# Will this change to a Trainium2 kernel pass its check?

The kernel runs 3 model parts in a row (gemma, jetmoe, whisper) on the 8 cores of one Trainium2 chip. It is written with Tile and Bass and kept as a source tree under src/, which a build step joins into one file. The check builds it, runs it in the instruction-level simulator with the race detector on, and compares the outputs with a reference. The source before the change passes.

## The change

~~~diff
--- a/src/schedule.py
+++ b/src/schedule.py
@@ -45,7 +45,7 @@
     jetmoe.load_routed(j, 3)
 def jetmoe_to_whisper(j, w):
     head, tail = whisper.prepare(w), jetmoe.combine(j)
-    play((head, 1), (tail, 1), (head, 1), (tail, 1), (head, 1), tail, head)
+    play((head, 1), (tail, 1), (head, 1), (tail, 1), lambda: head.send(j.handed_on), tail, head)
     jetmoe.fallback(j)
     whisper.connect(w, jetmoe.handed(j))
     jetmoe.open_root(j)
--- a/src/whisper/loads.py
+++ b/src/whisper/loads.py
@@ -30,12 +30,15 @@
     w_o = [([k.w_oO], [(k.w_oO[:, 0::2], wo[0:128]), (k.w_oO[:, 1::2], wo[192:320])])]
     w_o += [([k.w_oC], [(k.w_oC[:].rearrange("p q c -> p (q c)"), mid)])]
     w_cq = (k.w_cq, runs(ins["w_cq"], NK))
-    k.stream.load("whisper_k", [*first, *(whole(*load) for load in (mem(0), *halves(k.w_ck, wck)))])
+    k.stream.load("whisper_vectors", first)
     k.qkv_loads = [whole(w, runs(ins["w_" + s], NK)) for w, s in zip(k.w_qkv, "qkv")]
+    k.k_loads = [whole(*load) for load in (mem(0), *halves(k.w_ck, wck))]
     k.frame_loads = [whole(*mem(f)) for f in range(1, 4)] + w_o
     k.frame_loads += [whole(*load) for load in (mem(4), mem(5), w_cq, *halves(k.w_cv, wcv))] + rest
 def load_qkv(k, after):
     k.stream.load("whisper_qkv", k.qkv_loads, after=after)
+def load_k(k, after):
+    k.stream.load("whisper_k", k.k_loads, after=after)
 def load_frames(k, after):
     k.stream.load("whisper_frames", k.frame_loads, after=after, flight=IN_FLIGHT)
 def load_late(k):
--- a/src/whisper/order.py
+++ b/src/whisper/order.py
@@ -14,7 +14,7 @@
 from src.whisper.cross_query import (
     cross_q, cross_q_products, cross_q_tiles, cross_qc_tile, fold_cq, spread_cq, swap_cq,
 )
-from src.whisper.loads import load_early, load_frames, load_last, load_late, load_qkv
+from src.whisper.loads import load_early, load_frames, load_k, load_last, load_late, load_qkv
 from src.whisper.mlp import exchange_partials, final_residual, fold_up, gather_output, mlp, reduce_columns
 from src.whisper.plan import core_registers, remote_tiles
 from src.whisper.project import co_projection, o_projection, residual, residual_columns
@@ -46,10 +46,9 @@
     qkv_bias(k)
     load_qkv(k, after=keep_warm(k, 5, 7))
     k.ex = Exchange(k.net, [tile[:] for tile in k.remote], sends=20, lanes=1, tally=True)
-    yield
+    handed_on = yield
+    load_k(k, handed_on)
     k.ex.everyone(k.hello[:], k.second[:], repeat="R p q -> S (R p) q")
-    k.background.run("T00 T01 k_bias K00 K01")
-    k.background.settle()
     yield
     k.ex.settle()
 def connect(k, handed):
@@ -64,7 +63,7 @@
     out = residual_columns(k)
     warm(5, 4)
     ln1_transpose(k)
-    run("T10 T11")
+    run("T00 T01 k_bias")
     project_qkv(k, 0)
     project_qkv(k, 1)
     out()
@@ -74,11 +73,11 @@
     drip(k)
     project_qkv(k, 2)
     self_transposes(k)
-    run("T20 K10")
+    run("K00 K01")
     self_scores(k, 0)
     self_scores(k, 1)
     evacuate_v(k)
-    run("K11 M0 T21")
+    run("T10 T11 T20")
     warm(1, 0)
     self_softmax(k, 0)
     self_softmax(k, 1)
@@ -87,12 +86,12 @@
     self_mix(k, (0, 1))
     gather_mixO(k)
     drip(k)
-    run("T30 K20 K21")
+    run("K10 K11 M0 T21")
     self_transposes_c(k)
-    run("T31 T40")
+    run("T30")
     self_scores(k, 2)
     self_softmax(k, 2)
-    run("K30")
+    run("K20")
     self_mix_transpose(k, (2,))
     warm(1, 0)
     self_mix(k, (2,))
@@ -102,12 +101,12 @@
     run = k.background.run
     row_tables(k)
     late_constants(k)
-    run("own K31")
+    run("own T31 K21 T40")
     k.background.settle()
     k.res1 = residual(k, k.xb, 4, 0, "res1")
     o_projection(k, lambda: run("T41 M2"), lambda: run("norms"))
     drip(k)
-    run("K40 T50 T51 K41 K50 K51 M4 v_bias")
+    run("K30 K31 K40 T50 T51 K41 K50 K51 M4 v_bias")
     fold_cq(k)
 def value(k, f):
     k.background.run("V%d0 V%d1" % (f, f))
~~~

## Review

The change moves the whisper_k load behind a handed_on value and moves background pieces T, K between run calls. What do the lines of src/whisper/order.py show about the order of prepare?

~~~text
$ cat -n src/whisper/order.py | sed -n '1,80p'
1	from functools import partial
2	from src.common.arena import Space
3	from src.common.base import F32
4	from src.common.exchange import Exchange
5	from src.common.matmul import keep_warm, make_zeros
6	from src.common.plan import KV_BANKS_BESIDE_SCORES, WHISPER, WHISPER_BANKS
7	from src.common.program import Layer
8	from src.common.steps import Background
9	from src.whisper.config import D, T
10	from src.whisper.cross_attn import (
11	    cross_mix, cross_norm, cross_out, cross_scores, cross_softmax, cross_spread, cross_transpose, gather_cmix,
12	)
13	from src.whisper.cross_kv import conflicts, kv_units, swap_k, swap_v
14	from src.whisper.cross_query import (
15	    cross_q, cross_q_products, cross_q_tiles, cross_qc_tile, fold_cq, spread_cq, swap_cq,
16	)
17	from src.whisper.loads import load_early, load_frames, load_last, load_late, load_qkv
18	from src.whisper.mlp import exchange_partials, final_residual, fold_up, gather_output, mlp, reduce_columns
19	from src.whisper.plan import core_registers, remote_tiles
20	from src.whisper.project import co_projection, o_projection, residual, residual_columns
21	from src.whisper.self_attn import (
22	    evacuate_qk, evacuate_v, gather_mixC, gather_mixO, ln1_normalize, ln1_transpose, project_qkv, self_mix,
23	    self_mix_transpose, self_scores, self_softmax, self_transposes, self_transposes_c, swap_c,
24	)
25	from src.whisper.vectors import constants, feature_columns, late_constants, more_constants, qkv_bias, row_tables
26	class Whisper(Layer):
27	    def __init__(self, program):
28	        super().__init__(program, "whisper", Space(program.arena, "whisper", WHISPER, WHISPER_BANKS))
29	        self.mark = {}
30	        self.oT = None
31	        self.drips = []
32	def drip(k, n=1):
33	    for _ in range(min(n, len(k.drips))):
34	        k.drips.pop(0)()
35	def prepare(k):
36	    k.remote = remote_tiles(k)
37	    load_early(k)
38	    yield
39	    k.nc.scalar.preload_act_table_set("natural_log_exp_and_others")
40	    make_zeros(k, "first")
41	    core_registers(k)
42	    constants(k)
43	    k.background = Background(k, kv_units(k), conflicts)
44	    k.lnA, out = feature_columns(k, k.rowsA, "early", "lnA", "columns", F32)
45	    out()
46	    qkv_bias(k)
47	    load_qkv(k, after=keep_warm(k, 5, 7))
48	    k.ex = Exchange(k.net, [tile[:] for tile in k.remote], sends=20, lanes=1, tally=True)
49	    yield
50	    k.ex.everyone(k.hello[:], k.second[:], repeat="R p q -> S (R p) q")
51	    k.background.run("T00 T01 k_bias K00 K01")
52	    k.background.settle()
53	    yield
54	    k.ex.settle()
55	def connect(k, handed):
56	    (x,) = handed.columns(D)
57	    k.x = x[0:T, :]
58	    k.nc.scalar.preload_act_table_set("natural_log_exp_and_others")
59	def self_attention(k):
60	    run, warm = k.background.run, partial(keep_warm, k)
61	    ln1_normalize(k)
62	    load_frames(k, after=k.mark["x"])
63	    load_late(k)
64	    out = residual_columns(k)
65	    warm(5, 4)
66	    ln1_transpose(k)
67	    run("T10 T11")
68	    project_qkv(k, 0)
69	    project_qkv(k, 1)
70	    out()
71	    more_constants(k)
72	    evacuate_qk(k)
73	    swap_c(k)
74	    drip(k)
75	    project_qkv(k, 2)
76	    self_transposes(k)
77	    run("T20 K10")
78	    self_scores(k, 0)
79	    self_scores(k, 1)
80	    evacuate_v(k)
~~~

prepare in src/whisper/order.py has three yields, at lines 38, 49 and 53; the old code ran T00, T01, k_bias, K00, K01 and settled the background before the third. Which resumption delivers the sent value, by the lines of src/schedule.py?

~~~text
$ cat -n src/schedule.py | sed -n '1,80p'
1	from src.common.steps import play, run
2	from src.gemma import order as gemma
3	from src.jetmoe import order as jetmoe
4	from src.whisper import order as whisper
5	def run_layers(program):
6	    with program.tc.manual_schedule():
7	        g, j, w = gemma.Gemma(program), jetmoe.Jetmoe(program), whisper.Whisper(program)
8	        gemma.attention(g)
9	        gemma.first_group(g)
10	        gemma_to_jetmoe(g, j)
11	        jetmoe.before_routed(j)
12	        jetmoe.routed(j)
13	        jetmoe_to_whisper(j, w)
14	        whisper.self_attention(w)
15	        whisper.self_output(w)
16	        whisper.cross_attention(w)
17	        whisper.cross_mixing(w)
18	        whisper.cross_output(w, stores=lambda: jetmoe.collected(j))
19	def gemma_to_jetmoe(g, j):
20	    mlp, tail = gemma.other_groups(g), gemma.output(g, first=jetmoe.D)
21	    run(mlp, 1)
22	    jetmoe.begin(j)
23	    run(mlp)
24	    jetmoe.route(j, 0)
25	    run(tail, 1)
26	    jetmoe.prefetch(j, after=g.hidden_sent)
27	    jetmoe.receive(j, gemma.handed(g))
28	    for t in range(3):
29	        run(tail, 1)
30	        if t == 0:
31	            jetmoe.load_routed(j, 1)
32	        else:
33	            jetmoe.route(j, t)
34	    run(tail, 1)
35	    jetmoe.tile_ahead(j, 0, between=lambda: run(tail, 1))
36	    jetmoe.tile_ahead(j, 1)
37	    run(tail, 1)
38	    jetmoe.load_routed(j, 2, after=g.last_sum)
39	    jetmoe.last_tiles(j)
40	    run(tail)
41	    jetmoe.connect(j)
42	    for t in range(4):
43	        gemma.store(g, t)
44	    jetmoe.load_shared_down(j)
45	    jetmoe.load_routed(j, 3)
46	def jetmoe_to_whisper(j, w):
47	    head, tail = whisper.prepare(w), jetmoe.combine(j)
48	    play((head, 1), (tail, 1), (head, 1), (tail, 1), (head, 1), tail, head)
49	    jetmoe.fallback(j)
50	    whisper.connect(w, jetmoe.handed(j))
51	    jetmoe.open_root(j)
52	    w.drips += jetmoe.collections(j)
~~~

The lines of schedule.py and order.py alone do not show how often head is resumed. How do play and Background in src/common/steps.py work, and does play catch the end of a generator reached inside a lambda?

~~~text
$ cat -n src/common/steps.py | sed -n '1,80p'
1	def run(steps, count=None):
2	    while count is None or count > 0:
3	        try:
4	            next(steps)
5	        except StopIteration:
6	            return
7	        if count is not None:
8	            count -= 1
9	def play(*steps):
10	    for step in steps:
11	        if callable(step):
12	            step()
13	        elif isinstance(step, tuple):
14	            run(*step)
15	        else:
16	            run(step)
17	class Background:
18	    def __init__(self, k, units, conflicts):
19	        self.k, self.units, self.conflicts = k, units, conflicts
20	        self.copy_out, self.pending, self.loads = None, "", []
21	    def run(self, names, load=1):
22	        for name in names.split():
23	            assert not (self.pending and self.conflicts(self.pending, name)), (self.pending, name)
24	            copy_out = self.units.pop(name)()
25	            self.settle()
26	            self.copy_out, self.pending = copy_out, name
27	            for _ in range(min(load, len(self.loads))):
28	                self.loads.pop(0)(self.k.last)
29	    def settle(self):
30	        if self.copy_out:
31	            self.copy_out()
32	        self.copy_out, self.pending = None, ""
33	    def load_rest(self, instruction):
34	        while self.loads:
35	            self.loads.pop(0)(instruction)
~~~

play calls a callable without catching StopIteration; two (head, 1) steps reach line 49, so the lambda that replaces the third sends into that yield and stops at line 53. Is handed_on set in combine by then, and what is it?

~~~text
$ cat -n src/jetmoe/order.py | sed -n '80,159p'
80	    hs = [shared_activate(k, 0)]
81	    shared_products(k, 1)
82	    slot_scales_prepare(k)
83	    slot_scales(k)
84	    hs.append(shared_activate(k, 1))
85	    evacuate_gathered(k, (ND - 1,))
86	    shared_products(k, 2)
87	    shared_turn(k, 0, hs[0])
88	    evacuate_gathered(k, range(0, 4))
89	    shared_turn(k, 1, hs[1])
90	    hs.append(shared_activate(k, 2))
91	    evacuate_gathered(k, range(4, BLOCKS_BEFORE))
92	    shared_products(k, 3)
93	    shared_turn(k, 2, hs[2])
94	def routed(k):
95	    p = k.pipe
96	    keep_own_rows(k)
97	    gate_section(k, p)
98	    sent = shared_gather_send(k)
99	    load_window_starts(k)
100	    up_start_section(k, p)
101	    for arrival in sent:
102	        k.ex.announce(arrival)
103	    up_section(k, p)
104	    down_section(k, p)
105	def combine(k):
106	    shared = shared_rows_exchange(k)
107	    rows = [send_rows(k, i) for i in range(len(BATCHES))]
108	    k.rows_sent = k.ex.last_send
109	    yield
110	    k.ex.announce(shared)
111	    for g in range(N_GROUPS):
112	        start_sums(k, g)
113	    for i, groups in enumerate(BATCHES):
114	        k.ex.announce(rows[i])
115	        for g in groups:
116	            finish_sums(k, g)
117	            copy_sums(k, g)
118	        hand_on(k, i)
119	    k.handed_on = k.ex.last_send
120	    yield
121	    k.ex.settle()
122	def fallback(k):
123	    flag = k.nc.values_load(k.flag[:], min_val=0, max_val=N_CORES * E + E)
124	    with k.tc.If(flag > 0, preferred_fallthrough_block=False):
125	        recompute_dense(k)
126	def open_root(k):
127	    k.ex_root = Exchange(k.net, [k.y[:]], sends=len(BATCHES) * TB, lanes=len(BATCHES), stream="root")
128	def collections(k):
129	    return [lambda i=i, b=b: collect(k, i, b) for b in range(TB) for i in range(len(BATCHES))]
130	def collected(k):
131	    k.ex_root.root_arrived([k.y[:]])
132	    look_back(k.nc, [k.y])
133	    return [lambda _, b=b: store(k, b) for b in range(TB)]
134	def handed(k):
135	    return Handed([k.x_next[:]])
~~~

Line 119 of src/jetmoe/order.py sets handed_on before the second yield of combine, so the two (tail, 1) steps supply it. Which banks does src/common/plan.py give to whisper?

~~~text
$ cat -n src/common/plan.py | sed -n '1,80p'
1	from src.common.arena import check_apart
2	CONST = (210688, 2304)
3	GEMMA = {
4	    "h2": (0, 18432),
5	    "hid0": (18432, 18432),
6	    "hid1": (36864, 18432),
7	    "hid2": (55296, 18432),
8	    "hid3": (73728, 18432),
9	    "wo": (92160, 9216),
10	    "wr": (101376, 9216),
11	    "w0": (110592, 24576),
12	    "w1": (135168, 24576),
13	    "w2": (159744, 24576),
14	    "keep": (184320, 26368),
15	}
16	GEMMA_Y = (162176, 18432)
17	JETMOE = {
18	    "ring": (0, 90112),
19	    "hs_all": (90112, 11264),
20	    "mine2": (105472, 1024),
21	    "mine0": (159744, 1536),
22	    "xT": (110592, 16384),
23	    "recv": (126976, 8192),
24	    "rows": (135168, 8064),
25	    "ws": (143232, 11264),
26	    "early": (154496, 5248),
27	    "x": (162176, 18432),
28	    "late": (180608, 3712),
29	    "keep": (184320, 23808),
30	    "next": (208128, 2560),
31	}
32	DENSE = {"w": (110592, 24576), "hid": (143232, 11264), "x": (188416, 19712)}
33	WHISPER = {
34	    "remote": (0, 32768),
35	    "first": (32768, 57344),
36	    "memT": (90112, 15360),
37	    "late": (106496, 28672),
38	    "early": (135168, 8064),
39	    "wide": (143232, 15744),
40	    "work": (180608, 27520),
41	    "x": (208128, 2560),
42	}
43	GEMMA_BANKS = {
44	    "xT": (0, 1, 6), "rot": 7, "k": 2, "v": 3, "q": (4, 5),
45	    "scores": 6, "turned": 1, "mix": 7,
46	    "gain": (2, 3), "y": (2, 3), "row_y": 1, "row_x": 1, "sum_y": 0, "sum_x": 6, "x1T": 0, "r2": 6,
47	    "w_gate": (4, 2), "w_up": (5, 3),
48	    "w_gate_piped": (0, 2, 4), "w_up_piped": (1, 3, 5),
49	    "y2": (6, 5), "row_z": (0, 0, 0, 1), "sum_z": (7, 2, 7, 0),
50	}
51	DOWN_BANKS = ((0, 3), (3, 3), (6, 3), (9, 3), (12, 2), (14, 2))
52	CUT_BANKS = ({"vector": 0, "scalar": 1}, {"vector": 2, "scalar": 3}, {"vector": 4}, {"scalar": 5})
53	TURN_BANKS = ((6, 7), (6, 7), (0, 1), (4, 5))
54	SUM_BANKS = ({"vector": 2, "scalar": 3}, {"vector": 6, "scalar": 7}, {"vector": 0}, {"scalar": 1})
55	WHISPER_BANKS = {
56	    "b_qkv": 2, "columns": 5,
57	    "x_own": 3, "hT": (7, 5), "qk": 6, "v": 7, "qk_turned": 5, "qkc_turned": 7,
58	    "self_scores": (6, 5, 7), "self_P": 6, "self_mix": 5,
59	    "project": (5, 6), "gram": 7,
60	    "memT": (0, 1),
61	    "cq_rows": 0, "cq_gb": 5, "cq": 7, "cq_turned": 7, "cqc": 5,
62	    "scores": (0, 3), "P": (0, 1, 3, 4), "norm": 0, "mix": 2, "mix_c": 5,
63	    "up_gb": 4, "x2_turned": 7, "up": (0, 1, 2, 3, 4), "ln3": 6, "down": (7, 5, 0), "reduce": 4,
64	}
65	KV_BANKS = [2, 3, 4]
66	KV_BANKS_BESIDE_SCORES = [6, 7]
67	check_apart([JETMOE[r] for r in ("ws", "early", "late")], [GEMMA[r] for r in ("hid0", "h2", "wo")])
68	check_apart([WHISPER[r] for r in ("first", "memT", "early")], [JETMOE[r] for r in ("recv", "ws", "keep")])
69	check_apart([JETMOE[r] for r in ("mine0", "mine2")], [*DENSE.values(), *(WHISPER[r] for r in WHISPER)])
70	check_apart([WHISPER[r] for r in ("remote", "first", "memT", "early")], DENSE.values())
71	check_apart([JETMOE["x"], JETMOE["next"]], [*DENSE.values(), *(WHISPER[r] for r in WHISPER if r != "x")])
72	assert GEMMA_Y == JETMOE["x"] and JETMOE["next"] == WHISPER["x"]
~~~

In src/whisper/cross_kv.py, what does each T, K and V unit read and write, and which units conflict?

~~~text
$ cat -n src/whisper/cross_kv.py | sed -n '1,80p'
1	from src.common.base import ALU, BF16, F32, P, ts
2	from src.common.evacuate import copy, shifted
3	from src.common.matmul import accumulate, turn
4	from src.common.plan import KV_BANKS
5	from src.whisper.config import HF, NF, NK
6	from src.whisper.vectors import vector_units
7	ON_ACT = (0,)
8	def conflicts(pending, name):
9	    return pending[0] == "T" and name[0] != "T" and pending[1] == name[1]
10	def kv_units(k):
11	    nc = k.nc
12	    k.space.lay(k, "memT", memT=[P, NK, HF])
13	    k.space.lay(k, "remote", kn=[P, 2 * HF], kco=[P, HF], vn=[P, NF, 320])
14	    k.space.lay(k, "remote", F32, b_ckf=[P, 3])
15	    k.kv_banks = list(KV_BANKS)
16	    def bank():
17	        k.kv_banks.append(k.kv_banks.pop(0))
18	        return k.kv_banks[-1]
19	    def frames(f):
20	        return slice(128 * f, 128 * f + 128)
21	    def transpose(f, half):
22	        def unit():
23	            pt = k.bank("memT", [P, 5, 128], BF16, turn=half)
24	            blocks = [k.mem[f][:, 5 * half + a :: NK] for a in range(5)]
25	            k.last = turn(nc, [pt[:, a, :] for a in range(5)], blocks, k.const.ident)
26	            dst = k.memT[:, 5 * half : 5 * half + 5, frames(f)]
27	            return lambda: copy(nc, "scalar" if half or f in ON_ACT else "vector", dst, pt[:])
28	        return unit
29	    def k_heads(f, n):
30	        cell = {}
31	        dst, bias = k.kn[:, HF * n + 128 * f : HF * n + 128 * f + 128], k.b_ckf[:, n : n + 1]
32	        cols = slice(192 * n, 192 * n + 128)
33	        def multiply(half):
34	            pairs = [(k.w_ck[half][:, a, cols], k.memT[:, 5 * half + a, frames(f)]) for a in range(5)]
35	            k.last = accumulate(nc, cell["ps"][:], pairs, start=half == 0, stop=half == 1)
36	        def first():
37	            cell["ps"] = k.bank(bank(), [P, 128])
38	            multiply(0)
39	        def second():
40	            multiply(1)
41	            return lambda: shifted(nc, "scalar" if n or f in ON_ACT else "vector", dst, cell["ps"][:], bias)
42	        def whole():
43	            first()
44	            return second()
45	        return first, second, whole
46	    def k_middle(f):
47	        def unit():
48	            ps = k.bank(bank(), [P, 128])
49	            for a in range(NK):
50	                for b in range(2):
51	                    nc.tensor.matmul(
52	                        ps[ts(b, 64), :], lhsT=k.w_ck[a // 5][:, a % 5, 128:192], rhs=k.memT[:, a, frames(f + b)],
53	                        start=a == 0, stop=a == NK - 1,
54	                    )
55	            def out():
56	                for b in range(2):
57	                    shifted(nc, "scalar", k.kco[0:64, frames(f + b)], ps[ts(b, 64), :], k.b_ckf[ts(b, 64), 2:3])
58	            return out
59	        return unit
60	    def v_frames(f):
61	        cell = {}
62	        def multiply(half):
63	            pairs = [(k.memT[:, 5 * half + a, frames(f)], k.w_cv[half][:, a, :]) for a in range(5)]
64	            k.last = accumulate(nc, cell["ps"][:], pairs, start=half == 0, stop=half == 1)
65	        def first():
66	            cell["ps"] = k.bank(bank(), [P, 320])
67	            multiply(0)
68	        def second():
69	            ps = cell["ps"]
70	            multiply(1)
71	            return lambda: nc.vector.tensor_tensor(out=k.vn[:, f, :], in0=ps[:], in1=k.b_cvb[:], op=ALU.add)
72	        return [first, second]
73	    k_bias, norms, own, v_bias = vector_units(k, bank)
74	    units = dict(k_bias=k_bias, norms=norms, own=own, v_bias=v_bias)
75	    for f in range(NF):
76	        v = v_frames(f)
77	        for n in range(2):
78	            units[f"T{f}{n}"] = transpose(f, n)
79	            for part, unit in zip(("a", "b", ""), k_heads(f, n)):
80	                units[f"K{f}{n}{part}"] = unit
~~~

cross_kv.py puts the T tiles in banks 0 and 1 and rotates the K and M tiles over banks 2, 3 and 4; conflicts only bars a K, M or V behind a pending T of the same frame. The moved PSUM banks are an open hazard. How does src/common/arena.py turn lay, tile and bank into memory?

~~~text
$ cat -n src/common/arena.py | sed -n '1,70p'
1	from src.common.base import BF16, BYTES, F32, product
2	SBUF_BYTES = 212992
3	N_BANKS = 8
4	BANK_BYTES = 2048
5	def rounded(n, to=32):
6	    return (n + to - 1) // to * to
7	def overlap(a, b):
8	    return a[0] < b[0] + b[1] and b[0] < a[0] + a[1]
9	def check_apart(one, other):
10	    shared = [(a, b) for a in one for b in other if overlap(a, b)]
11	    assert not shared, shared
12	class Arena:
13	    def __init__(self, sbuf, psum):
14	        self.sbuf, self.psum, self.count = sbuf, psum, 0
15	    def place(self, name, shape, dtype, at):
16	        size = product(shape[1:]) * BYTES[dtype]
17	        assert 0 <= at and at + size <= SBUF_BYTES and at % 32 == 0, (name, at, size)
18	        return self.sbuf.tile(list(shape), dtype, name=name, offset=at)
19	    def bank(self, name, shape, dtype, bank):
20	        size = product(shape[1:]) * BYTES[dtype]
21	        assert bank * BANK_BYTES + size <= N_BANKS * BANK_BYTES, (name, bank, size)
22	        self.count += 1
23	        return self.psum.tile(list(shape), dtype, name=f"{name}_{self.count}", offset=bank * BANK_BYTES)
24	class Space:
25	    def __init__(self, arena, layer, regions, banks):
26	        self.arena, self.layer, self.regions, self.banks = arena, layer, regions, banks
27	        ranges = sorted(regions.values())
28	        for n, one in enumerate(ranges):
29	            check_apart([one], ranges[n + 1 :])
30	        assert sum(ranges[-1]) <= SBUF_BYTES, (layer, ranges[-1])
31	        self.used = dict.fromkeys(regions, 0)
32	    def tile(self, region, name, shape, dtype=BF16, at=None):
33	        first, size = self.regions[region]
34	        need = rounded(product(shape[1:]) * BYTES[dtype])
35	        if at is None:
36	            at = self.used[region]
37	            self.used[region] += need
38	        assert at + need <= size, (self.layer, region, name, at, need, size)
39	        return self.arena.place(f"{self.layer}_{name}", shape, dtype, first + at)
40	    def lay(self, owner, region, dtype=BF16, **shapes):
41	        for name, shape in shapes.items():
42	            if isinstance(shape, tuple):
43	                tiles = [self.tile(region, f"{name}{i}", shape[1], dtype) for i in range(shape[0])]
44	            else:
45	                tiles = self.tile(region, name, shape, dtype)
46	            setattr(owner, name, tiles)
47	    def free(self, *regions):
48	        for region in regions:
49	            self.used[region] = 0
50	    def bank(self, role, shape, dtype=F32, turn=0):
51	        banks = role if isinstance(role, int) else self.banks[role]
52	        if not isinstance(banks, int):
53	            banks = banks[turn % len(banks)]
54	        return self.arena.bank(f"{self.layer}_{role}", shape, dtype, banks)
~~~

arena.py places bank tiles at fixed offsets. Background.run emits the next unit before the pending copy-out, so a tile may be held open. Which values do the later run calls of src/whisper/order.py, from line 80 on, pop?

~~~text
$ cat -n src/whisper/order.py | sed -n '76,155p'
76	    self_transposes(k)
77	    run("T20 K10")
78	    self_scores(k, 0)
79	    self_scores(k, 1)
80	    evacuate_v(k)
81	    run("K11 M0 T21")
82	    warm(1, 0)
83	    self_softmax(k, 0)
84	    self_softmax(k, 1)
85	    self_mix_transpose(k, (0, 1))
86	    warm(1, 0)
87	    self_mix(k, (0, 1))
88	    gather_mixO(k)
89	    drip(k)
90	    run("T30 K20 K21")
91	    self_transposes_c(k)
92	    run("T31 T40")
93	    self_scores(k, 2)
94	    self_softmax(k, 2)
95	    run("K30")
96	    self_mix_transpose(k, (2,))
97	    warm(1, 0)
98	    self_mix(k, (2,))
99	    gather_mixC(k)
100	    drip(k, 2)
101	def self_output(k):
102	    run = k.background.run
103	    row_tables(k)
104	    late_constants(k)
105	    run("own K31")
106	    k.background.settle()
107	    k.res1 = residual(k, k.xb, 4, 0, "res1")
108	    o_projection(k, lambda: run("T41 M2"), lambda: run("norms"))
109	    drip(k)
110	    run("K40 T50 T51 K41 K50 K51 M4 v_bias")
111	    fold_cq(k)
112	def value(k, f):
113	    k.background.run("V%d0 V%d1" % (f, f))
114	    k.background.settle()
115	    swap_v(k, f, f + 1)
116	def cross_attention(k):
117	    bg, run = k.background, k.background.run
118	    bg.settle()
119	    swap_k(k, 0, 4)
120	    swap_k(k, 4, 6)
121	    drip(k, 2)
122	    cross_q_products(k)
123	    spread_cq(k)
124	    cross_q(k)
125	    run("V00 V01 V10 V11")
126	    swap_cq(k)
127	    drip(k)
128	    cross_q_tiles(k)
129	    bg.settle()
130	    k.kv_banks[:] = KV_BANKS_BESIDE_SCORES
131	    k.res2 = residual(k, k.x1f, 5, 2, "res2", more=6)
132	    swap_v(k, 0, 2)
133	    drip(k, 2)
134	    cross_scores(k, 0)
135	    cross_qc_tile(k)
136	    cross_softmax(k, 0)
137	    value(k, 2)
138	    drip(k)
139	    cross_scores(k, 1)
140	    cross_softmax(k, 1)
141	    k.nc.scalar.preload_act_table_set("gelu_apprx_tanh_and_others")
142	    value(k, 3)
143	    drip(k)
144	    value(k, 4)
145	    cross_norm(k, 0)
146	    value(k, 5)
147	def cross_mixing(k):
148	    for g in range(2):
149	        for j in range(2):
150	            cross_transpose(k, j, g)
151	    keep_warm(k, 1, 6)
152	    cross_mix(k, [(g, f) for g in range(2) for f in range(4)] + [(0, 4), (1, 4)])
153	    cross_norm(k, 1)
154	    cross_spread(k)
155	    keep_warm(k, 1, 6)
~~~

Which banks do the steps of src/whisper/self_attn.py between the moved run calls use?

~~~text
$ cat -n src/whisper/self_attn.py | sed -n '8,87p'
8	def ln1_normalize(k):
9	    nc = k.nc
10	    st = k.tile("work", "ln1_st", [T, 3, 6], F32)
11	    mv = k.tile("work", "ln1_mv", [T, 2], F32)
12	    k.mark["x"] = row_moments(nc, mv[:], st[:], k.x)
13	    rstd = k.tile("work", "ln1_rstd", [T, 1], F32)
14	    rsqrt_by_log(nc, rstd[:], mv[:, 1:2], eps=k.eps[:T])
15	    k.xn = k.tile("early", "xn", [T, D])
16	    for half in (ts(0, D // 2), ts(1, D // 2)):
17	        nc.vector.tensor_scalar(
18	            out=k.xn[:, half], in0=k.x[:, half], scalar1=mv[:, 0:1], scalar2=rstd[:], op0=ALU.subtract, op1=ALU.mult
19	        )
20	def ln1_transpose(k):
21	    nc = k.nc
22	    k.hT = k.tile("early", "hT", [P, NK, T])
23	    parts = [(range(0, 6), "vector"), (range(6, NK), "scalar")]
24	    banks = [k.bank("hT", [P, len(tiles), T], BF16, turn=n) for n, (tiles, _) in enumerate(parts)]
25	    for ps, (tiles, _) in zip(banks, parts):
26	        turn(nc, [ps[:, n, :] for n in range(len(tiles))], [k.xn[:, a::NK] for a in tiles], k.const.ident)
27	    for ps, (tiles, engine) in zip(banks, parts):
28	        for n, a in enumerate(tiles):
29	            affine(nc, engine, k.hT[:, a, :], ps[:, n, :], k.lnA[:, a, 0:1], k.lnA[:, a, 1:2])
30	def project_qkv(k, n):
31	    if n == 0:
32	        k.qk_ps = k.bank("qk", [T, 2, CW])
33	        k.v_ps = k.bank("v", [T, CW])
34	    ps = k.v_ps[:] if n == 2 else k.qk_ps[:, n, :]
35	    accumulate(k.nc, ps, [(k.hT[:, a, :], k.w_qkv[n][:, a, :]) for a in range(NK)])
36	def evacuate_qk(k):
37	    k.qk = k.tile("early", "qk", [T, 2, CW])
38	    k.nc.vector.tensor_tensor(out=k.qk[:], in0=k.qk_ps[:], in1=k.b_qkvb[:, 0:2, :], op=ALU.add)
39	def evacuate_v(k):
40	    k.v = k.tile("early", "v", [T, CW])
41	    k.nc.vector.tensor_tensor(out=k.v[:], in0=k.v_ps[:], in1=k.b_qkvb[:, 2, :], op=ALU.add)
42	def swap_c(k):
43	    def moves(par):
44	        at = (128, 0)[par]
45	        return [(1, [(k.qkc_in[:, n, :], k.qk[:, n, at : at + 32])]) for n in range(2)]
46	    k.ex.pair(moves)
47	def self_transposes(k):
48	    k.qkT = k.tile("early", "qkT", [P, 2, T])
49	    turn_out(k, "vector", k.qkT[:], "qk_turned", [k.qk[:, n, bass.ds(k.o_at, 128)] for n in range(2)])
50	def self_transposes_c(k):
51	    ptc = k.bank("qkc_turned", [64, 2, T], BF16)
52	    k.qkcT = k.tile("work", "qkcT", [64, 2, T])
53	    for n in range(2):
54	        blocks = [k.qk[:, n, bass.ds(k.c_at, 32)], k.qkc_in[:, n, :]]
55	        turn(k.nc, [ptc[0:32, n, :], ptc[32:64, n, :]], blocks, k.const.ident)
56	    copy(k.nc, "vector", k.qkcT[:], ptc[:])
57	def self_scores(k, h):
58	    if h == 0:
59	        k.s_ps = [k.bank("self_scores", [T, T], turn=n) for n in range(2)]
60	        k.s_mx, k.s_nm, k.s_sum, k.s_rl = (k.tile("work", n, [T, 3], F32) for n in ("s_mx", "s_nm", "s_sum", "s_rl"))
61	        k.sP = k.tile("work", "sP", [T, 3, T])
62	    if h == 2:
63	        k.s_ps.append(k.bank("self_scores", [T, T], turn=2))
64	        q, kk = k.qkcT[:, 0, :], k.qkcT[:, 1, :]
65	    else:
66	        q, kk = k.qkT[ts(h, 64), 0, :], k.qkT[ts(h, 64), 1, :]
67	    s, hh = k.s_ps[h][:], slice(h, h + 1)
68	    accumulate(k.nc, s, [(k.const.ident[:T, :T], k.mask[:]), (q, kk)])
69	    row_maximum(k.nc, k.s_mx[:, hh], k.s_nm[:, hh], s, SCALE)
70	def self_softmax(k, h):
71	    hh = slice(h, h + 1)
72	    exponentials(k.nc, k.sP[:, h, :], k.s_ps[h][:], k.s_nm[:, hh], k.s_sum[:, hh], SCALE)
73	    divide(k.nc, k.sP[:, h, :], k.s_sum[:, hh], k.s_rl[:, hh])
74	def self_mix_transpose(k, heads):
75	    k.sPT = k.tile("work", "sPT" + ("O" if len(heads) == 2 else "C"), [T, len(heads), T])
76	    turn_out(k, "vector", k.sPT[:], "self_P", [k.sP[:, h, :] for h in heads])
77	def self_mix(k, heads):
78	    nc = k.nc
79	    if len(heads) == 2:
80	        mo = k.bank("self_mix", [P, 2, T])
81	        for j in range(2):
82	            nc.tensor.matmul(
83	                mo[:, j, :], lhsT=k.v[:, bass.ds(k.o_at, 128)], rhs=k.sPT[:, j, :], start=True, stop=True
84	            )
85	        k.mixO = k.tile("work", "mixO", [P, T])
86	        copy(nc, "vector", k.mixO[0:64, :], mo[0:64, 0, :])
87	        copy(nc, "scalar", k.mixO[64:128, :], mo[64:128, 1, :])
~~~

Line 81 of order.py now ends on T20 in bank 0, still pending when warm(1, 0) runs at lines 82 and 86. Does the second number of keep_warm in src/common/matmul.py name a PSUM bank, what does it write, and is that a full new tile in the named bank?

~~~text
$ cat -n src/common/matmul.py | sed -n '1,50p'
1	from src.common.base import BF16, P
2	from src.common.evacuate import copy
3	def accumulate(nc, out, pairs, start=True, stop=True, raises=None, **how):
4	    pairs = list(pairs)
5	    for n, (lhsT, rhs) in enumerate(pairs):
6	        last = nc.tensor.matmul(out, lhsT, rhs, start=start and n == 0, stop=stop and n == len(pairs) - 1, **how)
7	        if raises is not None:
8	            raises[0].signal(last, *(raises[1] if n == len(pairs) - 1 else ()))
9	    return last
10	def accumulate_in_parts(nc, out, pairs, cuts):
11	    pairs, last = list(pairs), None
12	    for n, (lhsT, rhs) in enumerate(pairs):
13	        if n in cuts:
14	            yield last
15	        last = nc.tensor.matmul(out, lhsT, rhs, start=n == 0, stop=n == len(pairs) - 1)
16	def multiply_used(nc, out, lhsT, rhs, register, whole, **how):
17	    if not whole:
18	        out, rhs = out.shape_from_register(register), rhs.shape_from_register(register)
19	    return nc.tensor.matmul(out, lhsT, rhs, skip_group_check=True, **how)
20	def turn(nc, outs, blocks, ident, raises=None):
21	    for n, (out, block) in enumerate(zip(outs, blocks)):
22	        rows = block.shape[0]
23	        last = nc.tensor.transpose(out, block, ident[0:rows, 0:rows])
24	        if raises is not None:
25	            raises[0].signal(last, *(raises[1] if n == len(outs) - 1 else ()))
26	    return last
27	def multiply_out(k, engine, out, role, pairs, turns=0):
28	    ps = k.bank(role, list(out.shape), turn=turns)
29	    last = accumulate(k.nc, ps[:], pairs)
30	    copy(k.nc, engine, out, ps[:])
31	    return last
32	def turn_out(k, engine, out, role, blocks, turns=0):
33	    ps = k.bank(role, list(out.shape), BF16, turn=turns)
34	    turn(k.nc, [ps[:, n, :] for n in range(len(blocks))], blocks, k.const.ident)
35	    copy(k.nc, engine, out, ps[:])
36	def spread_row(nc, out, row, const):
37	    return nc.tensor.matmul(out, const.ones[0:1, 0 : out.shape[0]], row, start=True, stop=True)
38	def make_zeros(k, region, columns=512):
39	    k.zeros = k.tile(region, "zeros", [P, columns])
40	    k.nc.vector.memset(k.zeros[:], 0.0)
41	def keep_warm(k, n, bank):
42	    columns = k.zeros.shape[1]
43	    ps = k.bank(bank, [P, columns])
44	    for _ in range(n):
45	        last = k.nc.tensor.matmul(ps[:], k.zeros[:, 0:P], k.zeros[:], start=True, stop=True)
46	    return last
~~~

ps in keep_warm is a new [P, 512] tile in the named bank, so warm(1, 0) takes bank 0. What do docs/ say of a tile placed by offset over another tile that is still read later in traced order?

~~~text
$ grep -rnE 'offset=.*|placed (over|at|by)|later tile|older tile|new tile|reallocat|overlapping tile' docs/trainium-docs/programming-models/02-tile.md
(library or docs, not printed)
~~~

Lines 48 to 65 of 02-tile.md make the first write on reused bytes wait for the last use of earlier tiles. Does that last use include one traced later, and what then stops?

~~~text
$ cat -n docs/trainium-docs/programming-models/02-tile.md | sed -n '46,92p'
(library or docs, not printed)
~~~

The page on tile offsets answers that the first write of an overlapping tile waits for the last use of earlier tiles on its bytes; it names a deadlock for related cases and does not spell out a copy-out traced later. Does the changed kernel stop on the cycle between warm(1, 0) and the pending copy-out of T20?

## Verdict

1. The change sends handed_on into prepare, loads mem0 and w_ck later, and moves T, K and M units. Two (head, 1) steps reach the second yield, and combine sets handed_on (src/jetmoe/order.py line 119) before the lambda, so send returns at the third yield.
2. Background.run leaves the last copy-out pending. Before, line 81 of src/whisper/order.py ended on T21, in bank 1, and warm(1, 0) at lines 82 and 86 took bank 0. Now it ends on T20, half 0, in bank 0 (WHISPER_BANKS memT).
3. keep_warm places a new [P, 512] tile in bank 0. Its matmul waits for the last use of the T20 tile, which is the vector copy traced only within the run at line 90.
4. Ahead of that copy on vector, self_mix_transpose (line 85) copies the result of tensor transposes that stand behind the warm matmul. Under manual_schedule that order likely holds, so tensor waits for vector and vector for tensor. The deadlock weighs most.

Forecast: deadlock.

## The check

~~~text
tile_stack_gemma_jetmoe_whisper.py: 50 modules, 3106 lines
E   concourse.bass_interp.DeadlockException: Deadlock detected!
E   Tile whisper_0_162_7925 (needed by I-7926, InstMatmult from src/common/matmul.py:45) is waiting for a slot of tag 'offset=0 bytes=2048 bufs=1 align_bytes=32' of pool 'psum' (bufs=1); all of that tag's slots are held by whisper_memT_161_7918.
E   If the tiles on a line above must be live at the same time, raise bufs= for their tag or give some of them another tag.
E   If tiles on the same bytes must be live at the same time, give one of them other bytes, for example with offset= or a larger ring window.
Core 0 deadlocked waiting for tile slot whisper_0_162_7925 (space=PSUM, bytes=262144, tag=Some("offset=0 bytes=2048 bufs=1 align_bytes=32_psum_98")) in I-7926
(cores stuck: [0]; every core's waits and its program are in check.log)
1 failed
~~~

## Finding the cause

The check stopped at the build on the slot of whisper_0_162_7925, held by whisper_memT_161_7918, as traced. A patch that leaves T11 (bank 1) pending there moves T20 to the next run. Which code in src/whisper uses Background.loads or k.last, which that move would shift?

~~~text
$ grep -rnE '\.loads\b|load_rest|k\.last\b|load_last|\.free\(|warm\(' src/whisper
src/whisper/cross_kv.py:25:            k.last = turn(nc, [pt[:, a, :] for a in range(5)], blocks, k.const.ident)
src/whisper/cross_kv.py:35:            k.last = accumulate(nc, cell["ps"][:], pairs, start=half == 0, stop=half == 1)
src/whisper/cross_kv.py:64:            k.last = accumulate(nc, cell["ps"][:], pairs, start=half == 0, stop=half == 1)
src/whisper/order.py:17:from src.whisper.loads import load_early, load_frames, load_k, load_last, load_late, load_qkv
src/whisper/order.py:47:    load_qkv(k, after=keep_warm(k, 5, 7))
src/whisper/order.py:64:    warm(5, 4)
src/whisper/order.py:81:    warm(1, 0)
src/whisper/order.py:85:    warm(1, 0)
src/whisper/order.py:96:    warm(1, 0)
src/whisper/order.py:150:    keep_warm(k, 1, 6)
src/whisper/order.py:154:    keep_warm(k, 1, 6)
src/whisper/order.py:160:    warm(6, 6)
src/whisper/order.py:162:    co_projection(k, lambda: warm(2, 3))
src/whisper/order.py:165:    load_last(k, after=k.mark["x2s"])
src/whisper/order.py:166:    k.background.loads += stores()
src/whisper/order.py:167:    k.background.load_rest(k.mark["x2s"])
src/whisper/order.py:169:    warm(4, 6)
src/whisper/order.py:173:    warm(6, 5)
src/whisper/cross_query.py:10:    k.last = multiply_out(k, "vector", full[:], "cq_rows", [*pairs, (k.second[:], k.b_cq[:])])
src/whisper/loads.py:57:def load_last(k, after):
~~~

Background.loads is filled at line 166 of src/whisper/order.py, behind the moved units, so the move of T20 shifts no load. In the changed file the three warm(1, 0) calls stand at lines 81, 85 and 96. Does the kernel build and pass once T11 instead of T20 is pending across the first two?

The message names whisper_0_162, a keep_warm tile (src/common/matmul.py line 45) that waits for a PSUM slot at offset 0, held by whisper_memT_161. The changed line run("T10 T11 T20") ends on T20, whose half 0 takes bank 0 of WHISPER_BANKS memT (0, 1). Background.run leaves its copy-out untraced until the next run. Line 81, warm(1, 0), then takes bank 0 as well. Its matmul needs the last use of the memT tile, but that copy-out is traced only in the run of K10 K11 M0 T21, behind line 81 and behind self_mix_transpose. So neither can go first. The old line ended on T21 in bank 1. The change of that line to T20 set it off.

~~~diff
--- a/src/whisper/order.py
+++ b/src/whisper/order.py
@@ -77,7 +77,7 @@
     self_scores(k, 0)
     self_scores(k, 1)
     evacuate_v(k)
-    run("T10 T11 T20")
+    run("T10 T11")
     warm(1, 0)
     self_softmax(k, 0)
     self_softmax(k, 1)
@@ -86,7 +86,7 @@
     self_mix(k, (0, 1))
     gather_mixO(k)
     drip(k)
-    run("K10 K11 M0 T21")
+    run("T20 K10 K11 M0 T21")
     self_transposes_c(k)
     run("T30")
     self_scores(k, 2)
~~~

The build likely gets past the scheduler, because T11 in bank 1 is pending across warm(1, 0) and T20 takes bank 0 only afterwards and is settled by K10. The later load of mem0 and w_ck is kept. The kernel likely passes; the load inside the open collective is the remaining risk.

~~~text
tile_stack_gemma_jetmoe_whisper.py: 50 modules, 3106 lines
Relative error of output 0 in the simulator: 7.891e-03
Relative error of output 1 in the simulator: 8.938e-03
Relative error of output 2 in the simulator: 1.003e-02
1 passed
~~~

The fix was run again with one part left out at a time (lines of the changed kernel):
- src/whisper/order.py:80: needed; without it: E   KeyError: 'T20'
- src/whisper/order.py:89: needed; without it: E   AssertionError: ('T11', 'K10')

## Why

In the changed src/whisper/order.py, run("T10 T11 T20") ends on T20, whose memT tile takes PSUM bank 0. Background.run in src/common/steps.py leaves its copy-out pending until run("K10 K11 M0 T21"). Before that, warm(1, 0) places a keep_warm tile in bank 0. At the build, whisper_0_162_7925, needed by the matmul at src/common/matmul.py:45, waited for a slot held by whisper_memT_161_7918. With T20 moved to the start of the next run call, the kernel passed and kept the later load_k. The runs do not isolate which engine's order closed the cycle.

Across the first two warm(1, 0) calls, a pending T20 in bank 0 failed, while a pending tile in bank 1 held: T21 in the source before the change, T11 in the version that passed.

Read before the verdict: src/whisper/order.py:1-80, src/schedule.py:1-80, src/common/steps.py:1-80, src/jetmoe/order.py:80-159, src/common/plan.py:1-80, src/whisper/cross_kv.py:1-80, src/common/arena.py:1-70, src/whisper/order.py:76-155, src/whisper/self_attn.py:8-87, src/common/matmul.py:1-50, docs/trainium-docs/programming-models/02-tile.md:46-92.
